# Will this change to a Trainium2 kernel pass its check?

The kernel runs 3 model parts in a row (gptneo, difft, gpt2xl) on the 8 cores of one Trainium2 chip. It is written with Tile and Bass and kept as a source tree under src/, which a build step joins into one file. The check builds it, runs it in the instruction-level simulator with the race detector on, and compares the outputs with a reference. The source before the change passes.

## The change

~~~diff
--- a/src/layout.py
+++ b/src/layout.py
@@ -37,7 +37,7 @@
     )
     arena.row(k, gather + 12288, ("xrow", [80, 2048], BF16))
     arena.row(k, gather + 4096, ("d_h0", [128, 8, 12, 16], BF16))
-    xplan.weights(k, gather + 4096, gather + 8192)
+    xplan.weights(k, gather + 4096, gather)
     arena.row(k, gather + 8192, ("d_h1", [128, 8, 12, 32], BF16))
     arena.row(k, gather + 16384, ("d_h2", [128, 8, 12, 16], BF16))
     arena.row(k, front - 4096, ("d_hid", [128, 4, 2, 128], BF16))
--- a/src/schedule.py
+++ b/src/schedule.py
@@ -60,18 +60,21 @@
             steps.insert(4, (own_in.load, 0))
             steps.insert(8, (own_in.load, 1))
             steps.insert(11, (exchange.attn_fold, 0))
+            steps.append((exchange.attn_centre, 0))
         if t == 4:
             steps = [
-                (qkv.queries, 4), (exchange.attn_centre, 0), (qkv.keys, 4), (exchange.attn_norm, 0, False), (attn.scores, 3), (qkv.values, 4), (attn.weights, 3), (attn.mix, 3), (oproj.tile, 3)
+                (qkv.queries, 4), (exchange.attn_norm, 0, False), (qkv.keys, 4), (attn.scores, 3), (qkv.values, 4), (attn.weights, 3), (attn.mix, 3),
+                (oproj.tile, 3),
             ]
         n = go(k, at, n, *steps)
     return n
 def feed(k, at, n):
     up, down = (lambda g, j: (ffn.up, g, j)), (lambda g, u: (ffn.down, g, u))
     n = go(
-        k, at, n, (attn.scores, 4), up(0, 0), (attn.weights, 4), (attn.mix, 4), (exchange.attn_fold, 1), (oproj.tile, 4),
-        (load, lambda k, end: dplan.attention_loads(k, end) + xplan.qkv_loads(k, end), ("o", 4)), (exchange.attn_centre, 1), up(0, 1), (exchange.attn_norm, 1, True),
-        up(0, 2), (exchange.attn_fold, 2), up(0, 3), (exchange.attn_centre, 2), up(1, 0), (exchange.attn_norm, 2, True), *(up(1, j) for j in range(1, 4)), *(up(2, j) for j in range(4)),
+        k, at, n, (attn.scores, 4), up(0, 0), (attn.weights, 4), (exchange.attn_fold, 1), (attn.mix, 4), (exchange.attn_centre, 1), (oproj.tile, 4),
+        (load, lambda k, end: dplan.attention_loads(k, end) + xplan.qkv_loads(k, end), ("o", 4)), (exchange.attn_norm, 1, True), up(0, 1), up(0, 2),
+        (exchange.attn_fold, 2), up(0, 3), (exchange.attn_centre, 2), up(1, 0), (exchange.attn_norm, 2, True),
+        *(up(1, j) for j in range(1, 4)), *(up(2, j) for j in range(4)),
         (load, dplan.gate_loads, ("up", 2)),
     )
     q, kk = 0, 1
@@ -87,7 +90,8 @@
     up, down = (lambda g, c: (dffn.up, g, c)), (lambda g, u: (dffn.down, g, u))
     n = go(
         k, at, n, (dqkv.heads, 1, q), (dqkv.heads, 1, kk), (dqkv.turn, 1, q), (dqkv.values, 1), (neo_out.last,), (dex.attn_fold, 0), (dqkv.turn, 1, kk),
-        (dqkv.heads, 2, q), (rows.prepare, 0, k.m.y0T[:], E["d3"]), (dattn.scores, 1), (dex.attn_norm, 0, False), (rows.publish, 0, k.m.y0T[:]), (dattn.weights, 1), (dattn.turn, 1),
+        (dqkv.heads, 2, q), (rows.prepare, 0, k.m.y0T[:], E["d3"]), (dattn.scores, 1), (dex.attn_norm, 0, False), (rows.publish, 0, k.m.y0T[:]),
+        (dattn.weights, 1), (dattn.turn, 1),
         (dqkv.heads, 2, kk), (dattn.scores, 2), (dattn.mix, 1), (dqkv.turn, 2, q), (dqkv.values, 2), (load, xplan.first_keys, ("dv", 2)),
         (dattn.weights, 2), (dattn.out, 1), (doproj.tile, 1), (dattn.turn, 2), (dqkv.turn, 2, kk), (dattn.mix, 2), up(0, 0), (dattn.out, 2),
         (doproj.tile, 2), up(0, 1), (own.fetch,), (dattn.scores, 3), up(0, 2), up(0, 3), (dattn.weights, 3), (dattn.turn, 3), down(0, 0),
@@ -96,8 +100,8 @@
     )
     return go(
         k, at, n, up(1, 0), (dex.attn_fold, 2), (xenter.norm, True), up(1, 1), (dex.attn_norm, 2, False), (xenter.pick,), (xqkv.project,),
-        (load, xplan.value_load, ("xq",)), up(1, 2), *((xkeys.turn, u) for u in range(6, 9)), up(1, 3), *((xkeys.turn, u) for u in range(9, 12)),
-        (own.fetch,), (xattn.scores,), (xattn.softmax,), (load, xplan.up_load), down(1, 0), down(1, 1), down(1, 2), (xattn.mix,), (load, xplan.down_loads),
+        (load, xplan.value_load, ("xq",)), *((xkeys.turn, u) for u in range(6, 12)), (own.fetch,), (xattn.scores,), (xattn.softmax,),
+        (load, xplan.up_load), up(1, 2), up(1, 3), (xattn.mix,), (load, xplan.down_loads), down(1, 0), down(1, 1), down(1, 2),
         (xblocks.oproj,), *(down(1, u) for u in range(3, 6)), (xex.attn_out,), up(2, 0), (rows.arrived, 0), (dex.fold_out, 1), up(2, 1), up(2, 2),
         (rows.prepare, 1, k.m.y1T[:, :, :48], E["e1"]), (rows.publish, 1, k.m.y1T[:, :, :48]), up(2, 3), (xblocks.up,), *(down(2, u) for u in range(3)),
         (rows.arrived, 1),
~~~

## Review

The change moves the second argument of xplan.weights in src/layout.py from gather + 8192 to gather, and reorders steps in src/schedule.py. Which rows of src/layout.py lie around gather, and what are their byte ranges?

~~~text
$ cat -n src/layout.py | sed -n '1,80p'
1	from src.common import arena, consts, sems
2	from src.common.ctx import BF16, F32
3	from src.difft import config as dif
4	from src.difft import plan as dplan
5	from src.gpt2xl import config as xl
6	from src.gpt2xl import plan as xplan
7	from src.gptneo import config as neo
8	from src.gptneo import plan as nplan
9	def take(k):
10	    sems.take(k)
11	    place(k)
12	    arena.banks(k)
13	    consts.views(k)
14	def place(k):
15	    k.base = (k.nc.sbuf_usable_end - k.nc.sbuf_bytes_remaining + 31) // 32 * 32
16	    part = arena.row(
17	        k, 0,
18	        ("cb", [128, consts.COLS], BF16), ("ident", [128, 128], F32), ("hsel", [128, 2], F32), ("half", [128, 2], F32), ("ones", [128, 128], F32), ("eps", [128, 1], F32),
19	        ("vc1", [128, neo.VECS], F32), ("vc2", [128, dif.VECS], F32), ("vc3", [xl.P, xl.VECS], F32), ("vc4", [128, xl.VECS4], F32), ("vc5", [xl.LAST, 1], F32),
20	        ("lamc", [dif.E, 4], F32), ("lamp", [dif.E, 2], F32), ("lame", [128, 2], F32), ("cutv", [128, 2], F32),
21	        ("x_core", [128, 8], F32), ("selown", [128, xl.A], BF16), ("x3", [128, xl.D], BF16),
22	        ("ex_sq", [128, 512], F32), ("ex_ta", [128, 512], F32), ("ex_st", [128, 32], F32), ("ex_mm", [128, 32], F32),
23	        ("ex_ln", [128, 32], F32), ("ex_rs", [128, 32], F32), ("hown0", [128, 512], BF16), ("hown1", [128, 512], BF16),
24	        ("res", [128, neo.C, neo.T * neo.A], F32), ("y0T", [128, neo.C, neo.T * neo.A], BF16),
25	    )
26	    recv = arena.row(k, part, ("part0", [128, 2, 2048], BF16), ("part1", [128, 2, 2048], BF16))
27	    arena.row(k, part, ("cst", [128, consts.COLS], F32))
28	    arena.row(
29	        k, recv + 16384,
30	        ("vb1", [128, neo.B_UP], BF16), ("vrow1", [neo.M, 128], BF16), ("vb2", [128, dif.VECS], BF16), ("lamr", [4, dif.E], BF16), ("vb3", [xl.P, xl.VECS], BF16), ("vrow4", [xl.VECS4, 128], BF16), ("vrow5", [1, xl.LAST], BF16),
31	    )
32	    gather = arena.row(k, recv, ("recv", [128, 5, 2048], BF16))
33	    arena.row(k, recv + 1024, ("d_recv", [128, 5, dif.D], BF16))
34	    arena.row(k, recv + 16384, ("x_recv", [xl.B, xl.D], BF16))
35	    front = arena.row(
36	        k, gather, ("hT0", [128, 8, 16, 32], BF16), ("hT1", [128, 8, 16, 32], BF16), ("hT2", [128, 8, 16, 16], BF16), ("hid0", [128, 8, 2, 128], BF16)
37	    )
38	    arena.row(k, gather + 12288, ("xrow", [80, 2048], BF16))
39	    arena.row(k, gather + 4096, ("d_h0", [128, 8, 12, 16], BF16))
40	    xplan.weights(k, gather + 4096, gather + 8192)
41	    arena.row(k, gather + 8192, ("d_h1", [128, 8, 12, 32], BF16))
42	    arena.row(k, gather + 16384, ("d_h2", [128, 8, 12, 16], BF16))
43	    arena.row(k, front - 4096, ("d_hid", [128, 4, 2, 128], BF16))
44	    up = nplan.front(k, front)
45	    qkv = dplan.attention(k, front)
46	    out = qkv + 24576
47	    down, end = nplan.ffn(k, up, up + 32768, out)
48	    dplan.extra(k, out + 6144)
49	    ends = [dplan.gates(k, up) - down, dplan.work(k, down) - end, xplan.matrices(k, front, qkv, out) - up, xplan.work(k, down + 12800) - end]
50	    print("layout", end, k.nc.sbuf_usable_end - k.base - end, ends)
51	    assert max(ends) <= 0
~~~

Lines 32 to 47 show hT0 at gather (8192 bytes), d_h0 at gather + 4096 and d_h1 at gather + 8192 (8*12*32*2 = 6144 bytes). What does xplan.weights place, and where are its two arguments used in src/gpt2xl?

~~~text
$ grep -rnE '^def |arena\.row|arena\.at' src/gpt2xl/plan.py
7:def core_table():
14:def matrices(k, keys, qkv, out):
15:    arena.row(k, keys, ("x_k", [128, PAIRS * 4, 128], BF16))
16:    arena.row(k, qkv, ("x_wq", [P, C, COLS], BF16), ("x_wk", [P, C, COLS], BF16), ("x_wv", [P, C, COLS], BF16))
17:    arena.row(k, qkv, ("x_v", [128, PAIRS * 4, 128], BF16))
18:    arena.row(k, keys, ("x_up", [P, C, HID], BF16))
19:    arena.row(k, qkv, ("x_dn", [128, M, D], BF16))
20:    return arena.row(k, out, ("x_wo", [128, HP, D], BF16), ("yrow", [80, 2048], BF16))
21:def work(k, at):
22:    at = arena.row(k, at, ("xo", [16, 1536], BF16))
23:    return arena.row(
31:def weights(k, first, second):
32:    arena.row(k, first, ("ptd", [128, PAIRS, 4, 2, 2, H], BF16))
33:    arena.row(k, second, ("x_p", [PAIRS, 8, 2 * H, 16], BF16), ("x_psx", [PAIRS, 2 * H, E], BF16))
34:def small(k):
45:def cache(k, name, as_, pairs, gate):
53:def tall(name, dst, src, gate, long=False):
55:def rows(k, name):
57:def qkv_loads(k, gate):
59:def out_load(k, gate):
61:def first_keys(k, gate):
63:def other_keys(k, gate):
65:def value_load(k, gate):
67:def up_load(k):
69:def down_loads(k):
~~~

The listing showed that xplan.weights puts ptd at its first argument and x_p with x_psx at its second. What order do the steps of src/schedule.py have, before and behind the moved ones?

~~~text
$ cat -n src/schedule.py | sed -n '1,79p'
1	from src import layout, sections
2	from src.common import consts, own, rows, stream
3	from src.common.ctx import G
4	from src.difft import attn as dattn
5	from src.difft import exchange as dex
6	from src.difft import ffn as dffn
7	from src.difft import oproj as doproj
8	from src.difft import plan as dplan
9	from src.difft import prep as dprep
10	from src.difft import qkv as dqkv
11	from src.gpt2xl import attn as xattn
12	from src.gpt2xl import blocks as xblocks
13	from src.gpt2xl import enter as xenter
14	from src.gpt2xl import exchange as xex
15	from src.gpt2xl import keys as xkeys
16	from src.gpt2xl import plan as xplan
17	from src.gpt2xl import qkv as xqkv
18	from src.gptneo import attn, exchange, ffn, norm_in, oproj, own_in, plan, qkv
19	from src.gptneo import config as neo
20	from src.gptneo import out as neo_out
21	from src.loads import J
22	from src.order import E
23	def run(k):
24	    layout.take(k)
25	    with sections.section(k):
26	        at = {}
27	        n = front(k, at)
28	        n = feed(k, at, n)
29	        n = difft(k, at, n)
30	        gpt2xl(k, at, n)
31	        sections.finish(k)
32	    sections.store(k)
33	def go(k, at, n, *steps):
34	    for step, *args in steps:
35	        after = step(k, at, n, *args)
36	        n = n if after is None else after
37	    return n
38	def load(k, at, n, make, *slots):
39	    stream.issue(k, J, make(k, *([(k.s.gfull[at[j] % G], at[j] // G + 1)] for j in slots)))
40	def front(k, at):
41	    first, rest = plan.loads(k, consts.loads(k))
42	    stream.issue(k, J, first)
43	    k.pid = k.sp.partition_id()
44	    stream.issue(k, J, rest(dplan.small(k) + xplan.small(k)))
45	    k.act.preload_act_table_set(own.TABLE)
46	    consts.fill(k)
47	    n = go(k, at, 0, (norm_in.stats, 0))
48	    consts.build(k)
49	    n = go(k, at, n, (norm_in.scale, 0), (norm_in.turn, 0, 0), (norm_in.turn, 0, 1))
50	    for t in range(neo.T):
51	        steps = [
52	            (norm_in.stats, t + 1), (qkv.queries, t), (attn.scores, t - 1), (norm_in.scale, t + 1), (qkv.keys, t), (norm_in.turn, t + 1, 0),
53	            (attn.weights, t - 1), (qkv.values, t), (attn.mix, t - 1), (norm_in.turn, t + 1, 1), (oproj.tile, t - 1),
54	        ]
55	        steps = [s for s in steps if 0 <= s[1] < neo.T]
56	        if t == 2:
57	            steps += [(consts.vectors, i) for i in range(5)]
58	        if t == 3:
59	            steps.insert(2, (consts.settle,))
60	            steps.insert(4, (own_in.load, 0))
61	            steps.insert(8, (own_in.load, 1))
62	            steps.insert(11, (exchange.attn_fold, 0))
63	        if t == 4:
64	            steps = [
65	                (qkv.queries, 4), (exchange.attn_centre, 0), (qkv.keys, 4), (exchange.attn_norm, 0, False), (attn.scores, 3), (qkv.values, 4), (attn.weights, 3), (attn.mix, 3), (oproj.tile, 3)
66	            ]
67	        n = go(k, at, n, *steps)
68	    return n
69	def feed(k, at, n):
70	    up, down = (lambda g, j: (ffn.up, g, j)), (lambda g, u: (ffn.down, g, u))
71	    n = go(
72	        k, at, n, (attn.scores, 4), up(0, 0), (attn.weights, 4), (attn.mix, 4), (exchange.attn_fold, 1), (oproj.tile, 4),
73	        (load, lambda k, end: dplan.attention_loads(k, end) + xplan.qkv_loads(k, end), ("o", 4)), (exchange.attn_centre, 1), up(0, 1), (exchange.attn_norm, 1, True),
74	        up(0, 2), (exchange.attn_fold, 2), up(0, 3), (exchange.attn_centre, 2), up(1, 0), (exchange.attn_norm, 2, True), *(up(1, j) for j in range(1, 4)), *(up(2, j) for j in range(4)),
75	        (load, dplan.gate_loads, ("up", 2)),
76	    )
77	    q, kk = 0, 1
78	    return go(
79	        k, at, n, (own.fetch,), (dprep.cut,), *(down(0, u) for u in range(4)), (dprep.tables,), *(down(1, u) for u in range(5)), (dex.enter_fold, 0), down(1, 5),
~~~

Lines 62 to 74 show attn_fold 0 in tile 3 and the load gated on ("o", 4) that the change keeps behind oproj.tile 4. In which order do the last two functions run dffn.up, the attention of gpt2xl and the down steps?

~~~text
$ cat -n src/schedule.py | sed -n '78,110p'
78	    return go(
79	        k, at, n, (own.fetch,), (dprep.cut,), *(down(0, u) for u in range(4)), (dprep.tables,), *(down(1, u) for u in range(5)), (dex.enter_fold, 0), down(1, 5),
80	        (dex.enter_norm, 0, False), down(1, 6), down(1, 7), *(down(2, u) for u in range(4)), (dqkv.heads, 0, q), (dqkv.heads, 0, kk),
81	        (dqkv.turn, 0, q), (dqkv.values, 0), (dqkv.turn, 0, kk), (dex.enter_fold, 1), down(3, 0), (dattn.scores, 0), (dex.enter_norm, 1, False),
82	        down(3, 1), (dattn.weights, 0), (dattn.turn, 0), (dex.enter_fold, 2), down(3, 2), (dattn.mix, 0), (dex.enter_norm, 2, False), down(3, 3),
83	        (dattn.out, 0), (doproj.tile, 0), (load, dplan.down_load, ("dn", 3)), (load, xplan.out_load, ("do", 0)),
84	    )
85	def difft(k, at, n):
86	    q, kk = 0, 1
87	    up, down = (lambda g, c: (dffn.up, g, c)), (lambda g, u: (dffn.down, g, u))
88	    n = go(
89	        k, at, n, (dqkv.heads, 1, q), (dqkv.heads, 1, kk), (dqkv.turn, 1, q), (dqkv.values, 1), (neo_out.last,), (dex.attn_fold, 0), (dqkv.turn, 1, kk),
90	        (dqkv.heads, 2, q), (rows.prepare, 0, k.m.y0T[:], E["d3"]), (dattn.scores, 1), (dex.attn_norm, 0, False), (rows.publish, 0, k.m.y0T[:]), (dattn.weights, 1), (dattn.turn, 1),
91	        (dqkv.heads, 2, kk), (dattn.scores, 2), (dattn.mix, 1), (dqkv.turn, 2, q), (dqkv.values, 2), (load, xplan.first_keys, ("dv", 2)),
92	        (dattn.weights, 2), (dattn.out, 1), (doproj.tile, 1), (dattn.turn, 2), (dqkv.turn, 2, kk), (dattn.mix, 2), up(0, 0), (dattn.out, 2),
93	        (doproj.tile, 2), up(0, 1), (own.fetch,), (dattn.scores, 3), up(0, 2), up(0, 3), (dattn.weights, 3), (dattn.turn, 3), down(0, 0),
94	        (dex.attn_fold, 1), (own.fetch,), (dattn.mix, 3), down(0, 1), down(0, 2), (dex.attn_norm, 1, False), (xkeys.turn, 0), (dattn.out, 3),
95	        (doproj.tile, 3), *((xkeys.turn, u) for u in range(1, 6)), (dex.fold_out, 0), (xenter.send,), (load, xplan.other_keys, ("do", 3)),
96	    )
97	    return go(
98	        k, at, n, up(1, 0), (dex.attn_fold, 2), (xenter.norm, True), up(1, 1), (dex.attn_norm, 2, False), (xenter.pick,), (xqkv.project,),
99	        (load, xplan.value_load, ("xq",)), up(1, 2), *((xkeys.turn, u) for u in range(6, 9)), up(1, 3), *((xkeys.turn, u) for u in range(9, 12)),
100	        (own.fetch,), (xattn.scores,), (xattn.softmax,), (load, xplan.up_load), down(1, 0), down(1, 1), down(1, 2), (xattn.mix,), (load, xplan.down_loads),
101	        (xblocks.oproj,), *(down(1, u) for u in range(3, 6)), (xex.attn_out,), up(2, 0), (rows.arrived, 0), (dex.fold_out, 1), up(2, 1), up(2, 2),
102	        (rows.prepare, 1, k.m.y1T[:, :, :48], E["e1"]), (rows.publish, 1, k.m.y1T[:, :, :48]), up(2, 3), (xblocks.up,), *(down(2, u) for u in range(3)),
103	        (rows.arrived, 1),
104	    )
105	def gpt2xl(k, at, n):
106	    last, y2 = k.m.y1T[:, :, 48:], k.m.y2T[:]
107	    go(
108	        k, at, n, (xblocks.down,), (dex.fold_out, 2), (rows.prepare, 2, last, E["e2"]), (rows.publish, 2, last), (xex.fold_out,),
109	        (rows.prepare, 3, y2, E["x1"]), (rows.publish, 3, y2), (rows.arrived, 2), (rows.arrived, 3),
110	    )
~~~

In these lines of src/schedule.py the change moves up(1, 2) and up(1, 3) behind xattn.softmax. Which tiles and semaphores does the attention of gpt2xl use in src/gpt2xl/attn.py, and who writes ptd and x_p?

~~~text
$ cat -n src/gpt2xl/attn.py | sed -n '1,80p'
1	from src.common.ctx import ACT, ALU, AX, BF16, G
2	from src.common.stream import landed
3	from src.gpt2xl.config import B, E, H, HP
4	from src.gpt2xl.config import PAIRS as J2
5	from src.gpt2xl.config import SCALE
6	from src.gpt2xl.keys import SLOTS
7	from src.loads import J
8	def quadrants():
9	    return [(slice(64 * u + 32 * hp, 64 * u + 32 * hp + 32), u, hp) for u in range(2) for hp in range(HP)]
10	def scores(k, at, n):
11	    m, s, pe, act, dve = k.m, k.s, k.pe, k.act, k.dve
12	    dve.memset(m.ptd[:], 0.0).then_inc(s.xa_v, 1)
13	    pe.wait_ge(s.q_v, 6)
14	    for u in (at["keys", SLOTS - 2], at["keys", SLOTS - 1]):
15	        pe.wait_ge(s.gfree[u % G], u // G + 1)
16	    for i in range(4 * J2):
17	        out = k.bank[4 + i // 32][:, i % 32 * 16 : i % 32 * 16 + 16]
18	        last = pe.matmul(out, m.x_k[:, i, :], m.qd[:, i // 4 * 2 : i // 4 * 2 + 2, :, :], start=True, stop=True)
19	    last.then_inc(s.xa_pe, 1)
20	    all_ = k.psum[:, 4 * 512 : 7 * 512].rearrange("p (i u h r) -> p i u h r", u=2, h=H, r=2)
21	    kept = m.x_s[:].rearrange("p (i r) -> p i r", r=2)
22	    act.wait_ge(s.xa_pe, 1)
23	    for q, u, hp in quadrants():
24	        act.activation(out=kept[q], in_=all_[q, :, u, 2 * hp, :], func=ACT.Identity, scale=m.half[q, 0:1]).then_inc(s.xa_a, 1)
25	    for i, (q, u, hp) in enumerate(quadrants()):
26	        dve.wait_ge(s.xa_a, i + 1)
27	        last = dve.scalar_tensor_tensor(out=kept[q], in0=all_[q, :, u, 2 * hp + 1, :], scalar=m.half[q, 1:2], in1=kept[q], op0=ALU.mult, op1=ALU.add)
28	    last.then_inc(s.xa_v, 1)
29	    pe.wait_ge(s.xa_v, 2)
30	    rows = m.x_s[:].rearrange("p (j r) -> p r j", r=8)
31	    for r in range(8):
32	        pe.transpose(k.bank[4 + r // 4][:J2, r % 4 * 128 : r % 4 * 128 + 128], rows[:, r, :], m.ident[:])
33	    for u in range(2):
34	        for hp in range(HP):
35	            col = (u * HP + hp) * 2
36	            last = pe.matmul(k.bank[6][:J2, col : col + 2], m.kd[:, hp, u::2], m.hsel[:], start=True, stop=True)
37	    last.then_inc(s.xa_pe, 1)
38	def softmax(k, at, n):
39	    m, s, act, dve = k.m, k.s, k.act, k.dve
40	    W = 2 * H
41	    past = k.psum[:J2, 4 * 512 : 6 * 512].rearrange("j (r g t) -> j g r t", r=8, g=W)
42	    me = k.bank[6][:J2, :W]
43	    dve.wait_ge(s.xa_pe, 2)
44	    dve.tensor_reduce(out=m.x_mx[:], in_=past, axis=AX.XY, op=ALU.max).then_inc(s.xa_v, 1)
45	    dve.wait_ge(s.xa_v, 3)
46	    dve.tensor_tensor(out=m.x_m2[:], in0=m.x_mx[:], in1=me, op=ALU.max).then_inc(s.xa_v, 1)
47	    dve.wait_ge(s.xa_v, 4)
48	    dve.tensor_scalar(out=m.x_nm[:], in0=m.x_m2[:], scalar1=-SCALE, scalar2=None, op0=ALU.mult).then_inc(s.xa_v, 1)
49	    dve.wait_ge(s.xa_v, 5)
50	    dve.scalar_tensor_tensor(out=m.x_t[:], in0=me, scalar=SCALE, in1=m.x_nm[:], op0=ALU.mult, op1=ALU.add).then_inc(s.xa_v, 1)
51	    act.wait_ge(s.xa_v, 5)
52	    for g in range(W):
53	        last = act.activation(
54	            out=m.x_p[:, :, g, :], in_=past[:, g], func=ACT.Exp, scale=SCALE, bias=m.x_nm[:, g : g + 1], accum_out=m.x_r[:, g : g + 1]
55	        )
56	    last.then_inc(s.xa_a, 1)
57	    act.wait_ge(s.xa_v, 6)
58	    act.activation(out=m.x_es[:], in_=m.x_t[:], func=ACT.Exp).then_inc(s.xa_a, 1)
59	    dve.wait_ge(s.xa_a, 6)
60	    dve.tensor_tensor(out=m.x_den[:], in0=m.x_r[:], in1=m.x_es[:], op=ALU.add).then_inc(s.xa_v, 1)
61	    dve.wait_ge(s.xa_v, 7)
62	    dve.reciprocal(out=m.x_ri[:], in_=m.x_den[:]).then_inc(s.xa_v, 1)
63	    dve.wait_ge(s.xa_v, 8)
64	    ri = m.x_ri[:].unsqueeze(1).unsqueeze(3).to_broadcast([J2, 8, W, 16])
65	    dve.tensor_tensor(out=m.x_p[:], in0=m.x_p[:], in1=ri, op=ALU.mult).then_inc(s.xa_v, 1)
66	    dve.tensor_tensor(out=m.x_psf[:], in0=m.x_es[:], in1=m.x_ri[:], op=ALU.mult).then_inc(s.xa_v, 1)
67	    dve.wait_ge(s.xa_v, 10)
68	    dve.tensor_copy(out=m.x_psx[:], in_=m.x_psf[:].unsqueeze(2).to_broadcast([J2, W, E])).then_inc(s.xa_v, 1)
69	def mix(k, at, n):
70	    m, s, pe, act, dve = k.m, k.s, k.pe, k.act, k.dve
71	    pT = k.bank[6][:].bitcast(BF16)
72	    me = pT[:, 8 * J2 : 12 * J2].rearrange("p (g u j) -> p g j u", g=HP, u=2)
73	    pe.wait_ge(s.xa_v, 9)
74	    for r in range(8):
75	        pe.transpose(pT[:, r * J2 : r * J2 + J2], m.x_p[:, r].rearrange("j g t -> j (g t)"), m.identb[:J2, :J2])
76	    pe.wait_ge(s.xa_v, 11)
77	    for hp in range(HP):
78	        for u in range(2):
79	            col, g = (8 + hp * 2 + u) * J2, u * H + 2 * hp
80	            last = pe.transpose(pT[:, col : col + J2], m.x_psx[:, g : g + 2, :].rearrange("j g e -> j (g e)"), m.identb[:J2, :J2])
~~~

Line 12 clears ptd on the DVE with no wait of its own, and lines 54 and 65 write x_p while up(1, 2) is still to come. Which values do the constants of src/gpt2xl/config.py give for the sizes of ptd, x_p and x_psx?

~~~text
$ grep -rnE = src/gpt2xl/config.py
2:B, D, P, C = 48, 1600, 100, 16
3:H, E, HP = 4, 64, 2
4:COLS, STEP = H * E, 3 * E
5:PAIRS = B // 2
6:HID, M = 800, 7
7:LAST = HID - 128 * (M - 1)
8:A = 6
9:SCALE = 0.125
10:BLOCK = 400
11:SHARDS = {"gpt2xl_w_up": (None, ALL), "gpt2xl_b_up": (ALL,), "gpt2xl_w_down": (ALL, None)}
12:G_A, B_A, B_O, G_M, B_M, B_DOWN, VECS = 0, 16, 32, 48, 64, 80, 96
13:B_QKV, B_UP, VECS4 = 0, 6, 12
~~~

src/gpt2xl/config.py gave H = 4 and E = 64, so x_p and x_psx take 2048 + 1024 bytes on each of their PAIRS = 24 partitions. Which banks, slots, waits and hid buffers does dffn.up in src/difft/ffn.py use, and which engine stands behind each wait?

~~~text
$ cat -n src/difft/ffn.py | sed -n '1,58p'
1	from src.common import exchange, rows
2	from src.common.ctx import ACT, ALU, G
3	from src.common.stream import landed
4	from src.difft.config import A, C, GROUPS, M
5	from src.difft.exchange import hT, send
6	from src.loads import J
7	from src.order import E
8	def up(k, at, n, g, c2):
9	    at["gu", g, c2] = n
10	    m, s, pe, act, dve = k.m, k.s, k.pe, k.act, k.dve
11	    h = hT(k, g)
12	    nt = len(GROUPS[g])
13	    w = nt * 128
14	    b, sg = n % G, (m.sg0, m.sg1)[c2 % 2]
15	    if c2 == 0:
16	        pe.wait_ge(getattr(s, f"ag_f{g}"), 16)
17	        if g == 0:
18	            landed(pe, k, J["d_gate"])
19	            landed(pe, k, J["d_up"])
20	    pe.wait_ge(s.gfree[b], n // G)
21	    for i, weights in enumerate((m.d_gate, m.d_up)):
22	        out = k.bank[b][:, i * w : i * w + w].rearrange("p (r t) -> p r t", r=8)
23	        for c in range(C):
24	            last = pe.matmul(out, weights[:, c, c2 * 128 : c2 * 128 + 128], h[:, :, c, :], start=c == 0, stop=c == C - 1)
25	    last.then_inc(s.gfull[b], 1)
26	    act.wait_ge(s.gfull[b], n // G + 1)
27	    if c2 >= 2:
28	        sg_2 = at["gu", g, c2 - 2]
29	        act.wait_ge(s.gfree[sg_2 % G], sg_2 // G + 1)
30	    act.activation(out=sg[:, :w], in_=k.bank[b][:, :w], func=ACT.Silu).then_inc(s.sg_a, 1)
31	    dve.wait_ge(s.sg_a, M * g + c2 + 1)
32	    if c2 == 0:
33	        read = at["gd", g - 1] if g else at["dn", 3]
34	        dve.wait_ge(s.gfull[read % G], read // G + 1)
35	    dve.tensor_tensor(
36	        out=m.d_hid[:, c2, :nt, :].rearrange("p t (r a) -> p r t a", a=A), in0=sg[:, :w].rearrange("p (r t a) -> p r t a", r=8, a=A),
37	        in1=k.bank[b][:, w : 2 * w].rearrange("p (r t a) -> p r t a", r=8, a=A), op=ALU.mult,
38	    ).then_inc(s.gfree[b], 1)
39	    return n + 1
40	def down(k, at, n, g, u):
41	    m, s, pe = k.m, k.s, k.pe
42	    i, cb = u // 3, u % 3
43	    nup = at["gu", g, M - 1]
44	    part, after = exchange.buffer(k, E[f"e{g}"])[0], exchange.free(k, E[f"e{g}"])
45	    b = n % G
46	    if i == 0 and cb == 0:
47	        pe.wait_ge(s.gfree[nup % G], nup // G + 1)
48	        if g == 0:
49	            landed(pe, k, J["d_dn"])
50	    pe.wait_ge(s.gfree[b], n // G)
51	    for c in range(M):
52	        last = pe.matmul(k.bank[b][:], m.d_hid[:, c, i, :], m.d_dn[:, c, cb * 512 : cb * 512 + 512], start=c == 0, stop=c == M - 1)
53	    last.then_inc(s.gfull[b], 1)
54	    rows.evacuate(k, n, part[:, i, cb * 512 : cb * 512 + 512], 512, after)
55	    at["gd", g] = n
56	    if u == 3 * len(GROUPS[g]) - 1:
57	        send(k, g, E[f"e{g}"], n, getattr(s, f"a2a_e{g}"))
58	    return n + 1
~~~

src/difft/ffn.py showed that up takes bank n % G and waits on gfree. The change also moves down(1, 0) to down(1, 2) behind xattn.mix, and attn_fold, attn_centre and attn_norm of gptneo: which tiles, semaphores and engines do these three of gptneo use in src/gptneo/exchange.py?

~~~text
$ cat -n src/gptneo/exchange.py | sed -n '1,37p'
1	from src.common import exchange, own, rows
2	from src.common.ctx import ALU
3	from src.gptneo.config import A, B_DOWN, B_M, C, D, G_M, GROUPS
4	from src.order import E, Q
5	def tokens(tiles):
6	    return slice(tiles[0] * A, (tiles[-1] + 1) * A)
7	def send(k, tiles, x, n, rx):
8	    rows.complete(k.pool, k, n)
9	    src, read = exchange.buffer(k, x)
10	    t0, nt = tiles[0], len(tiles)
11	    exchange.scatter_rows(k, src[:, :nt, :], k.m.recv[:, t0 : t0 + nt, :], rx, read, A)
12	def attn_fold(k, at, n, g):
13	    m, s = k.m, k.s
14	    e, q = E[f"o{g}"], Q[f"o{g}"]
15	    x = m.res[:, :, tokens(GROUPS[g])]
16	    if e == 0:
17	        k.pe.wait_ge(s.res, 2)
18	        k.dve.wait_ge(s.res, 2)
19	    ps = own.fold(k, e, (getattr(s, f"a2a_o{g}"), exchange.SENDERS), [m.recv[:, t, :] for t in GROUPS[g]], m.sel16, D, C, A)
20	    own.add(k, e, x, ps, x)
21	    own.sums(k, e, q, x, 128, C, mean=True)
22	def attn_centre(k, at, n, g):
23	    own.centred(k, E[f"o{g}"], Q[f"o{g}"], k.m.res[:, :, tokens(GROUPS[g])], 128, C, D)
24	def attn_norm(k, at, n, g, load):
25	    m, s = k.m, k.s
26	    e, q = E[f"o{g}"], Q[f"o{g}"]
27	    x = m.res[:, :, tokens(GROUPS[g])]
28	    w = x.shape[2]
29	    own.rstd(k, e, q, w, 128, D, True, load)
30	    h, sent = own.buffer(k, q)
31	    own.apply(k, e, q, h[:, : C * w].rearrange("p (c t) -> p c t", c=C), 128, C, m.vc1[:, G_M : G_M + C], m.vc1[:, B_M : B_M + C])
32	    bias = m.vc1[:, B_DOWN : B_DOWN + C].unsqueeze(2).to_broadcast([128, C, w])
33	    k.dve.tensor_tensor(out=x, in0=x, in1=bias, op=ALU.add).then_inc(s.res, 1)
34	    k.pool.wait_ge(s.ex_v, own.DVE * (e + 1))
35	    exchange.gather(k, h[:, : C * w], hT(k, g).rearrange("p r c t -> p r (c t)"), getattr(s, f"ag_h{g}"), sent)
36	def hT(k, g):
37	    return (k.m.hT0, k.m.hT1, k.m.hT2)[g][:]
~~~

src/gptneo/exchange.py shows that these steps of gptneo call own.fold, own.sums, own.centred, own.rstd and own.apply. Which banks, ex_ tiles, counts and activation tables do these use in src/common/own.py?

~~~text
$ cat -n src/common/own.py | sed -n '1,80p'
1	from src.common.chunks import chunk
2	from src.common.ctx import ACT, ALU, AX
3	PE, DVE, NORM = 3, 10, 3
4	TABLE = "natural_log_exp_and_others"
5	def fetch(k, at, n):
6	    k.act.preload_act_table_set(TABLE)
7	def buffer(k, q):
8	    h, sent = ((k.m.hown0, k.s.txh0), (k.m.hown1, k.s.txh1))[q % 2]
9	    if q >= 2:
10	        k.dve.wait_ge(sent, 16 * (q // 2))
11	    return h, sent
12	def fold(k, e, rx, parts, sel, width, chunks, a, alone=False):
13	    p = width // chunks
14	    pe, s = k.pe, k.s
15	    pe.wait_ge(*rx)
16	    if e:
17	        pe.wait_ge(s.ex_v, DVE * e - 3)
18	    n = len(parts)
19	    out = k.bank[7][:p, : chunks * n * a].rearrange("p (c t) -> p c t", c=chunks)
20	    for t, rows in enumerate(parts):
21	        for c in range(chunks):
22	            last = pe.matmul(out[:, c, t * a : t * a + a], chunk(rows, width, c), sel, start=True, stop=True)
23	    last.then_inc(s.ex_pe, PE if alone else 1)
24	    return out
25	def add(k, e, out, psum, res, alone=False):
26	    k.dve.wait_ge(k.s.ex_pe, PE * e + 1)
27	    k.dve.tensor_tensor(out=out, in0=res, in1=psum, op=ALU.add).then_inc(k.s.ex_v, DVE if alone else 1)
28	def shaped(t, p, chunks, n):
29	    return t[:p, : chunks * n].rearrange("p (c t) -> p c t", c=chunks)
30	def totals(k, count, p, lo, hi):
31	    k.pe.wait_ge(k.s.ex_v, count[1])
32	    k.pe.matmul(k.bank[7][:p, lo:hi], k.m.ones[:p, :p], k.m.ex_st[:p, lo:hi], start=True, stop=True).then_inc(k.s.ex_pe, count[0])
33	def sums(k, e, q, x, p, chunks, mean):
34	    s, act, dve, m = k.s, k.act, k.dve, k.m
35	    n = x.shape[2]
36	    src = x
37	    if not mean:
38	        src = shaped(m.ex_sq, p, chunks, n)
39	        act.wait_ge(s.ex_v, DVE * e + 1)
40	        act.activation(out=src, in_=x, func=ACT.Square).then_inc(s.ex_a, 1)
41	        dve.wait_ge(s.ex_a, NORM * q + 1)
42	    dve.wait_ge(s.ex_v, DVE * e + 1)
43	    dve.tensor_reduce(out=m.ex_st[:p, :n], in_=src.rearrange("p c t -> p t c"), axis=AX.X, op=ALU.add).then_inc(s.ex_v, 1)
44	def centred(k, e, q, x, p, chunks, width):
45	    s, act, dve, m = k.s, k.act, k.dve, k.m
46	    n = x.shape[2]
47	    ta, sq = shaped(m.ex_ta, p, chunks, n), shaped(m.ex_sq, p, chunks, n)
48	    totals(k, (1, DVE * e + 2), p, 0, n)
49	    dve.wait_ge(s.ex_pe, PE * e + 2)
50	    dve.tensor_scalar(out=m.ex_mm[:p, :n], in0=k.bank[7][:p, :n], scalar1=1.0 / width, scalar2=None, op0=ALU.mult).then_inc(s.ex_v, 1)
51	    dve.wait_ge(s.ex_v, DVE * e + 3)
52	    dve.tensor_tensor(out=ta, in0=x, in1=m.ex_mm[:p, :n].unsqueeze(1).to_broadcast([p, chunks, n]), op=ALU.subtract).then_inc(s.ex_v, 1)
53	    act.wait_ge(s.ex_v, DVE * e + 4)
54	    act.activation(out=sq, in_=ta, func=ACT.Square).then_inc(s.ex_a, 1)
55	    dve.wait_ge(s.ex_a, NORM * q + 1)
56	    dve.tensor_reduce(out=m.ex_st[:p, :n], in_=sq.rearrange("p c t -> p t c"), axis=AX.X, op=ALU.add).then_inc(s.ex_v, 1)
57	def rstd(k, e, q, n, p, width, mean, load):
58	    s, act, m = k.s, k.act, k.m
59	    totals(k, (1, DVE * e + 5) if mean else (2, DVE * e + 2), p, 0, n)
60	    if load:
61	        fetch(k, None, None)
62	    act.wait_ge(s.ex_pe, PE * e + 3)
63	    act.activation(out=m.ex_ln[:p, :n], in_=k.bank[7][:p, :n], func=ACT.Ln, scale=1.0 / width, bias=m.eps[:p, 0:1]).then_inc(s.ex_a, 1)
64	    act.wait_ge(s.ex_a, NORM * q + 2)
65	    act.activation(out=m.ex_rs[:p, :n], in_=m.ex_ln[:p, :n], func=ACT.Exp, scale=-0.5).then_inc(s.ex_a, 1)
66	def gained(k, e, x, p, chunks, gain):
67	    n = x.shape[2]
68	    ta = shaped(k.m.ex_ta, p, chunks, n)
69	    k.pool.wait_ge(k.s.ex_v, DVE * e + 1)
70	    k.pool.tensor_tensor(out=ta, in0=x, in1=gain.unsqueeze(2).to_broadcast([p, chunks, n]), op=ALU.mult).then_inc(k.s.ex_g, 1)
71	def apply(k, e, q, h, p, chunks, gain, bias):
72	    s, dve, m = k.s, k.dve, k.m
73	    n = h.shape[2]
74	    over_t = lambda ap: ap.unsqueeze(2).to_broadcast([p, chunks, n])
75	    ta, tb = shaped(m.ex_ta, p, chunks, n), shaped(m.ex_sq, p, chunks, n)
76	    dve.wait_ge(s.ex_a, NORM * q + 3)
77	    dve.tensor_tensor(out=tb, in0=ta, in1=m.ex_rs[:p, :n].unsqueeze(1).to_broadcast([p, chunks, n]), op=ALU.mult).then_inc(s.ex_v, 2)
78	    dve.wait_ge(s.ex_v, DVE * e + 7)
79	    dve.tensor_tensor(out=ta, in0=tb, in1=over_t(gain), op=ALU.mult).then_inc(s.ex_v, 1)
80	    dve.wait_ge(s.ex_v, DVE * e + 8)
~~~

own.py uses bank 7, and the fetch of the table only before Ln. Which slots, waits on the part buffers and sends does oproj.tile hold in src/gptneo/oproj.py, in particular for the group that attn_fold 1 waits on?

~~~text
$ cat -n src/gptneo/oproj.py | sed -n '1,27p'
1	from src.common import exchange, rows
2	from src.common.ctx import G
3	from src.common.stream import landed
4	from src.gptneo.config import GROUP_OF, GROUPS, H
5	from src.gptneo.exchange import send
6	from src.loads import J
7	from src.order import E
8	def tile(k, at, n, t):
9	    m, s, pe = k.m, k.s, k.pe
10	    g, nmix = GROUP_OF[t], at["mix", t]
11	    part = exchange.buffer(k, E[f"o{g}"])[0][:, t - GROUPS[g][0], :]
12	    after = exchange.free(k, E[f"o{g}"])
13	    mix = (m.mix0, m.mix1)[t % 2]
14	    pe.wait_ge(s.gfree[nmix % G], nmix // G + 1)
15	    if t == 0:
16	        landed(pe, k, J["wo"])
17	    for cb in range(4):
18	        b = (n + cb) % G
19	        pe.wait_ge(s.gfree[b], (n + cb) // G)
20	        for hh in range(H):
21	            last = pe.matmul(k.bank[b][:], mix[:, hh, :], m.wo[:, hh, cb * 512 : cb * 512 + 512], start=hh == 0, stop=hh == H - 1)
22	        last.then_inc(s.gfull[b], 1)
23	        rows.evacuate(k, n + cb, part[:, cb * 512 : cb * 512 + 512], 512, after)
24	    at["o", t] = n + 3
25	    if t == GROUPS[g][-1]:
26	        send(k, GROUPS[g], E[f"o{g}"], n + 3, getattr(s, f"a2a_o{g}"))
27	    return n + 4
~~~

Which lines of src touch ptd, x_p, x_psx, hT0 or d_h0, so that every holder of the bytes from gather to gather + 4096 is known?

~~~text
$ grep -rnE 'm\.ptd|m\.x_p\b|m\.x_psx|hT0|d_h0|m\.x_recv|m\.d_recv|m\.recv|xrow|hid0' src
src/gptneo/own_in.py:16:        last = pe.transpose(ps[:, j, :], chunk(m.xrow[: T * A, :], D, c), m.identb[: T * A, : T * A])
src/gptneo/plan.py:38:        *(Load(f"own{t}", m.xrow[t * A : t * A + A, :], x[bass.ds(k.pid * A + t * 128, A), :]) for t in range(T)),
src/gptneo/ffn.py:10:    return (k.m.hid0, k.m.hid1, k.m.hid2)[g]
src/gptneo/exchange.py:11:    exchange.scatter_rows(k, src[:, :nt, :], k.m.recv[:, t0 : t0 + nt, :], rx, read, A)
src/gptneo/exchange.py:19:    ps = own.fold(k, e, (getattr(s, f"a2a_o{g}"), exchange.SENDERS), [m.recv[:, t, :] for t in GROUPS[g]], m.sel16, D, C, A)
src/gptneo/exchange.py:37:    return (k.m.hT0, k.m.hT1, k.m.hT2)[g][:]
src/gptneo/out.py:9:    ps = own.fold(k, e, (getattr(s, f"a2a_d{x}"), exchange.SENDERS), [m.recv[:, t, :] for t in tiles], m.sel16, D, C, A, alone)
src/difft/exchange.py:8:    return (k.m.d_h0, k.m.d_h1, k.m.d_h2)[g][:]
src/difft/exchange.py:10:    return [k.m.d_recv[:, i + 1, :] for i in GROUPS[g]]
src/difft/exchange.py:15:    exchange.scatter_rows(k, src[:, :nt, :D], k.m.d_recv[:, t0 : t0 + nt, :], rx, read, A)
src/layout.py:36:        k, gather, ("hT0", [128, 8, 16, 32], BF16), ("hT1", [128, 8, 16, 32], BF16), ("hT2", [128, 8, 16, 16], BF16), ("hid0", [128, 8, 2, 128], BF16)
src/layout.py:38:    arena.row(k, gather + 12288, ("xrow", [80, 2048], BF16))
src/layout.py:39:    arena.row(k, gather + 4096, ("d_h0", [128, 8, 12, 16], BF16))
src/gpt2xl/attn.py:12:    dve.memset(m.ptd[:], 0.0).then_inc(s.xa_v, 1)
src/gpt2xl/attn.py:54:            out=m.x_p[:, :, g, :], in_=past[:, g], func=ACT.Exp, scale=SCALE, bias=m.x_nm[:, g : g + 1], accum_out=m.x_r[:, g : g + 1]
src/gpt2xl/attn.py:65:    dve.tensor_tensor(out=m.x_p[:], in0=m.x_p[:], in1=ri, op=ALU.mult).then_inc(s.xa_v, 1)
src/gpt2xl/attn.py:68:    dve.tensor_copy(out=m.x_psx[:], in_=m.x_psf[:].unsqueeze(2).to_broadcast([J2, W, E])).then_inc(s.xa_v, 1)
src/gpt2xl/attn.py:75:        pe.transpose(pT[:, r * J2 : r * J2 + J2], m.x_p[:, r].rearrange("j g t -> j (g t)"), m.identb[:J2, :J2])
src/gpt2xl/attn.py:80:            last = pe.transpose(pT[:, col : col + J2], m.x_psx[:, g : g + 2, :].rearrange("j g e -> j (g e)"), m.identb[:J2, :J2])
src/gpt2xl/attn.py:87:            dst = m.ptd[q, :, :, u, :, 2 * hp + h]
src/gpt2xl/attn.py:104:        rhs = m.ptd[:, i // 4, i % 4].rearrange("p u r h -> p (u r h)")
src/gpt2xl/exchange.py:8:    ps = own.fold(k, e, (s.a2a_x0, exchange.SENDERS), [m.x_recv[:]], m.sel6, D, C, A)
src/gpt2xl/exchange.py:22:    ps = own.fold(k, e, (s.a2a_x1, exchange.SENDERS), [m.x_recv[:]], m.sel6, D, C, A, alone=True)
src/gpt2xl/blocks.py:19:    exchange.scatter_rows(k, part, k.m.x_recv[:], rx, exchange.buffer(k, x)[1], A)
~~~

Which sizes do the vectors and groups of gptneo have?

~~~text
$ grep -rnE = src/gptneo/config.py
2:T, D, C = 5, 2048, 16
3:H, E = 2, 128
4:M = 8
5:A = 16
6:SCALE = 0.0884
7:GROUPS = ((0, 1), (2, 3), (4,))
8:GROUP_OF = (0, 0, 1, 1, 2)
9:DOWN = ((1,), (2, 3), (4,), (0,))
10:SHARDS = {
14:G_A, B_A, B_O, G_M, B_M, B_DOWN, B_UP, VECS = 0, 16, 32, 48, 64, 80, 96, 104
~~~

The config gives GROUPS of tiles (0, 1), (2, 3), (4). Does the changed kernel pass the check?

## Verdict

1. Layout: x_p (2048 bytes) and x_psx (1024) move to gather up to gather + 3072. ptd starts at gather + 4096, d_h1 at gather + 8192. Layout lines 32 to 34 end recv at gather and x_recv below it. hT0 shares the bytes; its readers in ffn.up ran long before.
2. up(1, 2) and up(1, 3) now follow softmax. They read d_h1, which old x_p covered; the new place leaves d_h1 whole. This risk weighs most and does not fire.
3. sg0 and sg1: ffn.py lines 27 to 29 wait for the slot of up(1, 0) or up(1, 1); sg_a counts keep their order.
4. gptneo: fold, centre and norm keep their order, so ex_v and ex_a counts hold. attn_fold 1 waits on o1, sent at oproj.tile 3, earlier. xrow in hT1 is read before that send.
5. Open: the size of the early rows and dif.D; each weighed as small.

Forecast: passes.

## The check

~~~text
tile_stack_gptneo_difft_gpt2xl.py: 41 modules, 1809 lines
Relative error of output 0 in the simulator: 4.185e-03
Relative error of output 1 in the simulator: 6.020e-03
Relative error of output 2 in the simulator: 7.295e-03
1 passed
~~~

## What the pass rests on

The run passed with relative errors of 4.185e-03, 6.020e-03 and 7.295e-03. Layout line 41 places d_h1 at gather + 8192, and schedule.py now has up(1, 2) behind softmax. Does the kernel fail if x_p and x_psx alone go back to gather + 8192, with the new order of steps kept?

The new place of x_p and x_psx at gather keeps d_h1 whole until up(1, 2) and up(1, 3) have read it on PE. With the old place, the Exp of ACT at src/gpt2xl/attn.py line 54 writes bytes of d_h1 from gather + 8192 on, while the matmuls at src/difft/ffn.py line 24 still read them. Between scores and up(1, 2) the PE has no wait on that write, and ACT has none on those matmuls, so the kernel should fail with a data race or a conflicting read.

~~~diff
--- a/src/layout.py
+++ b/src/layout.py
@@ -37,7 +37,7 @@
     )
     arena.row(k, gather + 12288, ("xrow", [80, 2048], BF16))
     arena.row(k, gather + 4096, ("d_h0", [128, 8, 12, 16], BF16))
-    xplan.weights(k, gather + 4096, gather)
+    xplan.weights(k, gather + 4096, gather + 8192)
     arena.row(k, gather + 8192, ("d_h1", [128, 8, 12, 32], BF16))
     arena.row(k, gather + 16384, ("d_h2", [128, 8, 12, 16], BF16))
     arena.row(k, front - 4096, ("d_hid", [128, 4, 2, 128], BF16))
~~~

The build should succeed, and the run likely stops with RaceCondition between the x_p write of softmax on ACT and the d_h1 read of up(1, 2) or up(1, 3) on PE, or with a conflicting read of d_h1.

~~~text
tile_stack_gptneo_difft_gpt2xl.py: 41 modules, 1809 lines
E   concourse.bass_interp.WorkerRaceCondition: Worker process crashed during simulation: 1 (exit code 1), 2 (exit code 1), 3 (exit code 1), 4 (exit code 1), 5 (exit code 1), 6 (exit code 1), 7 (exit code 1), 8 (exit code 1)
E   Worker 1 raised bass_rust.RaceCondition: Single-core race (core 0)
E   WRITE(timed_kernel/x_p_142) without proper synchronization with prior op READ(timed_kernel/d_h1_144) which is PE instruction #2194, but this WRITE is only synchronized with PE instructions through #2181.
E   Prior Instruction I-4126 :  PE Matmult out=[dt.float32@psum_set+1280:[[4096, 128], [1, 256]]] in=[dt.bfloat16@timed_kernel/d_h1_144_set:[[3072, 128], [384, 8], [1, 32]], dt.bfloat16@timed_kernel/d_up_189_set+256:[[6144, 128], [1, 128]]] start_tensor_calc=True stop_tensor_calc=False tile_size=(128, 128) tile_position=(0, 0)  layer=timed_kernel
E   Current Instruction I-4088 : ACT Activation wait:S[xa_v]>=5 out=[dt.bfloat16@timed_kernel/x_p_142_set:[[1024, 24], [128, 8], [1, 16]], dt.float32@timed_kernel/x_r_244_set:[[8, 24], [1, 1]]] in=[dt.float32@psum_set+2048:[[4096, 24], [128, 8], [1, 16]], dt.float32@timed_kernel/x_nm_243_set:[[8, 24], [1, 1]], 0.125, 0] func=ActivationFunctionType.Exp  layer=timed_kernel
E   Prior READ AP: PhysicalAccessPattern(ap=[[3072, 128], [384, 8], [1, 32]], offset=0, dtype=dt.bfloat16, dynamic_ap_info=None, memref='timed_kernel/d_h1_144', memsetref='timed_kernel/d_h1_144_set', shape_register=None, bass_ap=None)
E   Current WRITE AP: PhysicalAccessPattern(ap=[[1024, 24], [128, 8], [1, 16]], offset=0, dtype=dt.bfloat16, dynamic_ap_info=None, memref='timed_kernel/x_p_142', memsetref='timed_kernel/x_p_142_set', shape_register=None, bass_ap=None)
E   Shadow view of prior READ:1222
E   Shadow view of current WRITE:2045
E   Prior Instruction Traceback:
E     File "test_sim_stack_gptneo_difft_gpt2xl.py", line 1161, in test_tile_stack_gptneo_difft_gpt2xl
E       _rtest()
E     File "test_sim_stack_gptneo_difft_gpt2xl.py", line 867, in test_tile_stack_gptneo_difft_gpt2xl
E       _ret = tile_stack_gptneo_difft_gpt2xl_kernel(tc, ins, outs)
E     File "src/main.py:9, in tile_stack_gptneo_difft_gpt2xl_kernel
E       schedule__run(common_ctx__Ctx(tc, ins, outs))
E     File "src/schedule.py:29, in schedule__run
E       n = schedule__difft(k, at, n)
E     File "src/schedule.py:101, in schedule__difft
E       return schedule__go(
E     File "src/schedule.py:35, in schedule__go
E       after = step(k, at, n, *args)
E     File "src/difft/ffn.py:24, in difft_ffn__up
E       last = pe.matmul(out, weights[:, c, c2 * 128 : c2 * 128 + 128], h[:, :, c, :], start=c == 0, stop=c == difft_config__C - 1)
E   Current Instruction Traceback:
E     File "test_sim_stack_gptneo_difft_gpt2xl.py", line 1161, in test_tile_stack_gptneo_difft_gpt2xl
E       _rtest()
E     File "test_sim_stack_gptneo_difft_gpt2xl.py", line 867, in test_tile_stack_gptneo_difft_gpt2xl
E       _ret = tile_stack_gptneo_difft_gpt2xl_kernel(tc, ins, outs)
E     File "src/main.py:9, in tile_stack_gptneo_difft_gpt2xl_kernel
E       schedule__run(common_ctx__Ctx(tc, ins, outs))
E     File "src/schedule.py:29, in schedule__run
E       n = schedule__difft(k, at, n)
E     File "src/schedule.py:101, in schedule__difft
E       return schedule__go(
E     File "src/schedule.py:35, in schedule__go
E       after = step(k, at, n, *args)
E     File "src/gpt2xl/attn.py:53, in gpt2xl_attn__softmax
E       last = act.activation(
E   caused by RuntimeError: in instruction I-4088: OpDebugInfo(OpDebugInfoData { op_name: None, tensorizer_id: None, filename: Some("tile_stack_gptneo_difft_gpt2xl.py"), lineno: Some(1139), bass_funcname: Some("gpt2xl_attn__softmax"), kernel_name: Some("test_tile_stack_gptneo_difft_gpt2xl:timed_kernel"), 
E   (The other workers' errors are in this exception's `raised`, and on stderr.)
1 failed
~~~

## Why

In src/schedule.py the change moves up(1, 2) and up(1, 3) behind xattn.softmax, and in src/layout.py it moves x_p and x_psx from gather + 8192 to gather. There these two take 2048 + 1024 bytes and end below ptd at gather + 4096 and d_h1 at gather + 8192. The changed kernel passed. With only the old place put back, the race detector raised RaceCondition: the Exp on ACT wrote x_p without synchronization with a PE matmul of dffn.up that read d_h1. The runs do not isolate the other moved steps.

In these sources, x_p over d_h1 held with up(1, 2) and up(1, 3) issued before softmax and failed with them issued after it, while that later order held with x_p clear of d_h1.

Read before the verdict: src/layout.py:1-80, src/schedule.py:1-79, src/schedule.py:78-110, src/gpt2xl/attn.py:1-80, src/difft/ffn.py:1-58, src/gptneo/exchange.py:1-37, src/common/own.py:1-80, src/gptneo/oproj.py:1-27.
